# Will this change to a Trainium2 kernel pass its check?

The kernel runs 3 model parts in a row (persimmon, moonl, qwen317) on the 8 cores of one Trainium2 chip. It is written with Tile and Bass and kept as a source tree under src/, which a build step joins into one file. The check builds it, runs it in the instruction-level simulator with the race detector on, and compares the outputs with a reference. The source before the change passes.

## The change

~~~diff
--- a/src/common/job.py
+++ b/src/common/job.py
@@ -13,7 +13,7 @@
         self.early, self.late = tc.alloc_semaphore("section_open"), tc.alloc_semaphore("section_result")
         self.stream = Stream(self, depth=12)
         self.exchange = Exchange(self)
-        self._rank = None
+        self.rank_on_act, self._rank = self.act.partition_id(), None
         self.done, self.results, self.sends = None, [], 0
     @property
     def rank(self):
--- a/src/persimmon/norm_in.py
+++ b/src/persimmon/norm_in.py
@@ -1,19 +1,37 @@
 from concourse import mybir
+from src.common.flip import flip_rows
 from src.common.norms import layer_stats, part_stats
 from src.common.order import Ring, Slot, hold
 from src.persimmon.config import BLOCKS, EPS
 Op, Act = mybir.AluOpType, mybir.ActivationFunctionType
-ON_ACT = (1, 2, 3, 4, 5)
+ROWS = 48
+ON_ACT = (2, 5, 8, 11, 14)
 def columns(job, landed):
     m = job.mem
     job.touch(m.norm_cols16, m.norm_cols)
     hold(job.dve, landed)
-    job.norm_cols_ready = job.V.tick(job.dve.tensor_copy(m.norm_cols[:], m.norm_cols16[:, 0, :]))
+    job.norm_cols_ready = job.V.tick(job.dve.tensor_copy(m.norm_cols[:], m.norm_cols16[:]))
+def norm_own(job, arrived):
+    m, dve = job.mem, job.dve
+    x, out = m.rows1, m.normed1
+    job.touch(x, out, m.room)
+    hold(dve, *arrived)
+    last = part_stats(job, [(i, x[:, 512 * i : 512 * i + 512]) for i in range(4)], m.room[:ROWS, :])
+    mean, scale, ready = layer_stats(job, last, EPS, m.room[:ROWS, :])
+    hold(dve, ready)
+    return job.V.tick(dve.tensor_scalar(out[:], x[:], mean, scale, Op.subtract, Op.mult))
+def flip(job, src, rows, out, normed, banks):
+    m = job.mem
+    job.touch(src, m.norm_cols)
+    hold(job.dve, job.norm_cols_ready)
+    hold(job.act, job.norm_cols_ready)
+    block = lambda k: src[:].rearrange("p (c k) -> p k c", k=BLOCKS)[:, k, :]
+    gain, bias = (lambda k: m.norm_cols[:, 0, k : k + 1]), (lambda k: m.norm_cols[:, 1, k : k + 1])
+    return flip_rows(job, block, rows, BLOCKS, banks, out, gain, bias, (normed, job.tables_ready))
 class Entry:
     def __init__(self, job):
         m = job.mem
-        self.job, self.rooms, self.rows = job, Ring([Slot(m.room), Slot(m.room2)]), Ring([Slot(m.normed0), Slot(m.normed1)])
-        self.tile, self.flipped = {}, {}
+        self.job, self.rooms, self.tile, self.flipped = job, Ring([Slot(m.room2), Slot(m.room_b)]), {}, {}
     def stats(self, t):
         job, room, x = self.job, self.rooms.next(), getattr(self.job.mem, f"input{t}")
         job.touch(room.t, x)
@@ -24,35 +42,31 @@
         self.tile[t] = x, room, layer_stats(self.job, last, EPS, room.t[:])
     def norm(self, t):
         job, act, dve = self.job, self.job.act, self.job.dve
-        (x, room, (mean, scale, ready)), rows = self.tile[t], self.rows.next()
-        job.touch(rows.t)
-        if t in ON_ACT:
-            shift = room.t[:, 28:29]
-            hold(dve, ready)
-            shifted = job.V.tick(dve.tensor_scalar(shift, mean, scale, -1.0, Op.mult, Op.mult))
-            hold(act, shifted, rows.free)
-            room.free = job.A.tick(act.activation(rows.t[:], x[:], Act.Identity, bias=shift, scale=scale))
+        x, room, (mean, scale, ready) = self.tile[t]
+        hold(dve, ready)
+        if t:
+            shifted = job.V.tick(dve.tensor_scalar(room.t[:, 28:29], mean, scale, -1.0, Op.mult, Op.mult))
+            hold(act, shifted)
+            room.free = job.A.tick(act.activation(x[:], x[:], Act.Identity, bias=room.t[:, 28:29], scale=scale))
         else:
-            hold(dve, ready, rows.free)
-            room.free = job.V.tick(dve.tensor_scalar(rows.t[:], x[:], mean, scale, Op.subtract, Op.mult))
-        self.tile[t] = rows, room.free
+            room.free = job.V.tick(dve.tensor_scalar(x[:], x[:], mean, scale, Op.subtract, Op.mult))
     def flip(self, t, banks):
-        job, m, (rows, normed) = self.job, self.job.mem, self.tile[t]
-        pe, dve, half = job.pe, job.dve, BLOCKS // 2
-        job.touch(m.norm_cols, m.hT, m.table16, rows.t)
-        blocks, self.flipped[t] = rows.t[:].rearrange("p (c k) -> p k c", k=BLOCKS), []
-        hold(pe, normed, job.tables_ready)
-        for i, bank in enumerate(banks):
-            job.touch(bank.pair)
-            hold(pe, bank.free)
-            for k in range(half):
-                last = pe.transpose(bank.b16[:, 128 * k : 128 * k + 128], blocks[:, half * i + k, :], job.ident)
-            rows.free = job.P.tick(last)
-            hold(dve, rows.free, job.norm_cols_ready)
-            gain = m.norm_cols[:, half * i : half * i + half].unsqueeze(2).broadcast_to([128, half, 128])
-            out = m.hT[:, half * i : half * i + half, 128 * t : 128 * t + 128]
-            src = bank.b16.rearrange("p (k i) -> p k i", k=half)
-            bank.free = job.V.tick(dve.tensor_tensor(out, src, gain, Op.mult))
-            self.flipped[t] += [bank.free] * half
-        return rows.free
+        job, (x, room, _) = self.job, self.tile[t]
+        job.touch(job.mem.hT)
+        out = job.mem.hT[:, :, 128 * t : 128 * t + 128]
+        marks, _ = flip(job, x, 128, out, room.free, banks)
+        self.flipped[t] = [marks[0]] * (BLOCKS // 2) + [marks[1]] * (BLOCKS // 2)
+def arrange(job):
+    m, marks = job.mem, []
+    src = m.first1
+    job.touch(m.hT)
+    for k in range(BLOCKS):
+        dst = m.hT[:, k, 384:].rearrange("p (t r i) -> p r t i", t=3, r=8)
+        part = src[:, :, k, :].rearrange("p r (t i) -> p r t i", i=16)
+        if k in ON_ACT:
+            marks.append(job.A.tick(job.act.activation(dst, part, Act.Copy)))
+        else:
+            marks.append(job.V.tick(job.dve.tensor_copy(dst, part)))
+    job.result([src], [marks[-1], marks[-2]])
+    return marks
 
--- a/src/persimmon/opening.py
+++ b/src/persimmon/opening.py
@@ -1,47 +1,50 @@
 from src.common import norms, tables
 from src.common.stream import Batch
-from src.persimmon import norm_in, plan, qkv
-from src.persimmon.rotate import Rotation, clear, ones, spread_gains
+from src.persimmon import norm_in, plan
+from src.persimmon.qkv import project
+from src.persimmon.rotate import Rotation, clear, spread_rows
 from src.persimmon.rotate import tables as turn_tables
 class Opening:
     def __init__(self, job):
         m = self.mem = job.mem
         self.job, job.x_marks, job.wqkv_marks = job, [], [[], []]
+        batches = [Batch(job, engine, f"own_rows{half}") for half, engine in enumerate((job.sp, job.act))]
+        plan.load_own_rows(job, 1, batches[1])
         plan.load_tile(job, 0)
         plan.load_projections(job, 0)
         plan.load_tile(job, 1)
         plan.load_projections(job, 1)
-        for t in range(2, 6):
-            plan.load_tile(job, t)
+        plan.load_tile(job, 2)
+        plan.load_own_rows(job, 0, batches[0])
+        self.own = [[b.landed()] for b in batches]
+        columns, self.rows, self.angles = (Batch(job, job.act, f"{n}_landed") for n in ("columns", "rows", "angles"))
         tables.load(job)
-        columns, self.rows, self.angles = (Batch(job, job.act, f"{n}_landed") for n in ("columns", "rows", "angles"))
         plan.load_norm_columns(job, columns)
         plan.load_rows(job, self.rows, self.angles)
-        plan.load_own_rows(job)
-        plan.load_weights(job)
         job.act.preload_act_table_set("natural_log_exp_and_others")
         norms.constants(job)
-        tables.cast(job)
-        job.columns_landed = columns.landed()
-        norm_in.columns(job, job.columns_landed)
-        ones(job)
         job.v_marks, job.qkT_marks = [None] * 6, [None] * 6
         clear(job)
-        self.entry, self.rotation, self.sets, self.full = norm_in.Entry(job), Rotation(job), {}, {}
+        normed = norm_in.norm_own(job, self.own[1])
+        tables.cast(job)
+        norm_in.columns(job, columns.landed())
+        job.touch(m.firstT1)
+        marks, _ = norm_in.flip(job, m.normed1, norm_in.ROWS, m.firstT1, normed, m.banks[4:6])
+        job.result([m.firstT1], marks)
     def spread(self, vectors):
         tables.vectors(self.job, vectors)
-        spread_gains(self.job, self.rows.landed(), self.angles.landed(), self.mem.banks[5])
+        spread_rows(self.job, self.rows.landed(), self.angles.landed(), self.banks(2))
         turn_tables(self.job)
+    def arrange(self):
+        marks = norm_in.arrange(self.job)
+        plan.load_weights(self.job, marks[-2:])
+        self.flipped.update(dict.fromkeys(range(3, 6), marks))
     def banks(self, t):
         return (self.mem.banks[t], self.mem.banks[3 + t]) if t < 3 else (self.mem.banks[1], self.mem.banks[3])
     def part(self, t, blocks):
-        qkv.project(self.job, t, self.entry.flipped[t], *self.banks(t), blocks)
-    def end(self, t):
-        self.full[t] = qkv.close(self.job, *self.banks(t))
+        self.full[t] = project(self.job, t, self.flipped[t], *self.banks(t), blocks)
     def quarter(self, t, i):
         self.part(t, range(4 * i, 4 * i + 4))
-        if i == 3:
-            self.end(t)
     def begin(self, t):
         self.sets[t] = self.rotation.begin(t, self.full[t], *self.banks(t))
     def measure(self, t):
@@ -51,50 +54,39 @@
     def flip(self, t, bank):
         self.rotation.flip(t, self.sets[t], self.mem.banks[bank])
     def enter(self, t):
-        return self.entry.flip(t, self.mem.banks[6:8])
+        self.entry.flip(t, self.mem.banks[6:8])
     def ready(self, t):
         self.entry.root(t)
         self.entry.norm(t)
-        if t < 5:
+        if t < 2:
             self.entry.stats(t + 1)
     def projections(self, vectors):
-        bias_banks = self.banks(2)
+        job = self.job
+        self.entry, self.rotation, self.sets, self.full = norm_in.Entry(job), Rotation(job), {}, {}
+        self.flipped = self.entry.flipped
         self.entry.stats(0)
         self.ready(0)
         self.enter(0)
         self.ready(1)
         self.part(0, range(0, 8))
-        qkv.bias_sum(self.job, *bias_banks, 0)
         self.enter(1)
         self.ready(2)
         self.part(0, range(8, 16))
-        qkv.bias_sum(self.job, *bias_banks, 1)
-        qkv.bias_terms(self.job, *bias_banks, self.rows.landed())
+        self.spread(vectors)
+        self.begin(0)
         self.part(1, range(0, 8))
         self.enter(2)
-        self.spread(vectors)
-        self.end(0)
-        self.begin(0)
-        self.ready(3)
         self.part(1, range(8, 16))
-        self.end(1)
         self.measure(0)
         self.begin(1)
         self.finish(0)
-        self.part(2, range(0, 8))
-        self.enter(3)
-        self.ready(4)
-        self.part(2, range(8, 16))
-        self.end(2)
+        self.arrange()
+        self.part(2, range(0, 16))
         self.measure(1)
         self.begin(2)
         self.finish(1)
         self.flip(0, 7)
-        tables.columns(self.job, self.mem.banks[6])
-        self.enter(4)
-        self.ready(5)
-    def last_tile(self):
-        plan.load_down(self.job, [self.enter(5)])
+        tables.columns(job, self.mem.banks[6])
     def close(self):
         plan.load_bias_rows(self.job, [self.sets[5].summed, self.sets[5].ready])
         plan.load_base(self.job, [self.full[5]])
--- a/src/persimmon/plan.py
+++ b/src/persimmon/plan.py
@@ -10,8 +10,9 @@
 VECTORS = [f"persimmon_{n}" for n in ("g_m", "b_m", "b_up")]
 def place(mem):
     put = mem.place
-    for t in range(6):
+    for t in range(3):
         put(f"input{t}", (128, 2048), BF16, 4096 * t, (0, 0))
+    put("first1", (128, 8, 16, 48), BF16, 12288, (0, 0))
     put("gathered0", (128, 8, 16, 32), BF16, 24576, (1, 4))
     put("gathered1", (128, 8, 16, 16), BF16, 32768, (1, 4))
     put("gathered2", (128, 8, 16, 48), BF16, 36864, (1, 4))
@@ -21,7 +22,7 @@
     put("wqkv", (128, 3, 16, 256), BF16, 49152, (0, 0))
     put("wup", (128, 16, 1024), BF16, 73728, (0, 4))
     put("wdn0", (128, 2, 2048), BF16, 106496, (3, 6))
-    put("wdn1", (128, 6, 2048), BF16, 114688, (0.5, 6))
+    put("wdn1", (128, 6, 2048), BF16, 114688, (0, 6))
     put("qz", (128, 4, 768), BF16, 106496, (0, 2))
     put("wo", (128, 2, 2048), BF16, 139264, (0, 2))
     put("kT", (128, 2, 768), BF16, 147456, (1, 2))
@@ -40,10 +41,10 @@
     put("head_gain", (128, 2, 64), F32, 183744, (0, 0))
     put("small_rows", (1, 896), BF16, 184256, (0, 0))
     put("norm_cols16", (128, 2, 16), BF16, 179968, (0, 0))
-    put("norm_cols", (128, 16), F32, 180032, (0, 0))
-    put("bias_terms", (33, 768), BF16, 195072, (0, 0.5))
-    put("normed0", (128, 2048), BF16, 131072, (0, 0))
-    put("normed1", (128, 2048), BF16, 135168, (0, 0))
+    put("norm_cols", (128, 2, 16), F32, 180032, (0, 0))
+    put("qkv_bias", (128, 768), BF16, 195072, (0.5, 0.5))
+    put("room_b", (128, 32), F32, 180416, (0, 0))
+    put("normed1", (48, 2048), BF16, 173056, (0, 0))
     put("table32", (128, 608), F32, 181248, (0, 0))
     put("vec_rows", (128, 128), BF16, 186048, (0, 0))
     put("base0", (49, 2048), BF16, 49152, (1, 2))
@@ -54,6 +55,7 @@
     attend.place(mem, "p_", 173056, (1, 2))
     for i in range(3):
         put(f"send{i}", (128, 2048), BF16, 181248 + 4096 * i, (1, 10))
+    put("firstT1", (128, 16, 48), BF16, 195072, (0, 0))
     put("flipped0", (128, 16, 32), BF16, 193536, (1, 4))
     put("flipped1", (128, 16, 16), BF16, 194560, (1, 4))
     put("flipped2", (128, 16, 48), BF16, 195072, (1, 4))
@@ -92,35 +94,30 @@
         at += src.shape[1]
     for j, n in enumerate(("cos", "sin")):
         angles.load(m.angles[:, j], ins[f"persimmon_{n}"].rearrange("(t p) c -> p t c", p=128))
-def load_weights(job):
+def load_weights(job, after):
     m, ins, load = job.mem, job.ins, job.stream.load
-    job.touch(m.wo, m.wup)
+    job.touch(m.wo, m.wup, m.wdn1)
     wo = ins["persimmon_w_o"].rearrange("(k p) c -> p k c", p=128)
-    job.wo_marks = [load(m.wo[:, k, :], wo[:, k, :]) for k in range(2)]
+    job.wo_marks = [load(m.wo[:, k, :], wo[:, k, :], after) for k in range(2)]
     wup = ins["persimmon_w_up"].rearrange("(k p) c -> p k c", p=128)
     job.wup_marks = [load(m.wup[:, 4 * k : 4 * k + 4, :], wup[:, 4 * k : 4 * k + 4, :]) for k in range(4)]
-def load_down(job, after):
-    m = job.mem
-    job.touch(m.wdn1)
-    wdn = job.ins["persimmon_w_down"].rearrange("(k p) c -> p k c", p=128)
-    parts = ((m.wdn1[:, 2 * k - 2 : 2 * k, :], wdn[:, 2 * k : 2 * k + 2, :]) for k in range(1, 4))
-    job.wdn_marks = [job.stream.load(dst, src, after) for dst, src in parts]
+    wdn = ins["persimmon_w_down"].rearrange("(k p) c -> p k c", p=128)
+    job.wdn_marks = [load(m.wdn1[:, 2 * k - 2 : 2 * k, :], wdn[:, 2 * k : 2 * k + 2, :]) for k in range(1, 4)]
 def load_down_rest(job, after):
     job.touch(job.mem.wdn0)
     wdn = job.ins["persimmon_w_down"].rearrange("(k p) c -> p k c", p=128)
     job.wdn_marks.append(job.stream.load(job.mem.wdn0[:], wdn[:, :2, :], after))
-def load_own_rows(job):
-    m = job.mem
-    job.touch(m.rows0, m.rows1)
-    job.own_marks = [[], []]
-    for t in range(6):
-        rows, j = getattr(m, f"rows{t // 3}"), t % 3
-        src = job.ins["persimmon_x"][bass.ds(job.rank * 16 + 128 * t, 16), :]
-        job.own_marks[t // 3].append(job.stream.load(rows[16 * j : 16 * j + 16, :], src))
+def own_rows(job, t, rank):
+    return job.ins["persimmon_x"][bass.ds(rank * 16 + 128 * t, 16), :]
+def load_own_rows(job, half, batch):
+    rows = getattr(job.mem, f"rows{half}")
+    job.touch(rows)
+    for j in range(3):
+        batch.load(rows[16 * j : 16 * j + 16, :], own_rows(job, 3 * half + j, job.rank if batch.engine is job.sp else job.rank_on_act))
 def load_base(job, after):
     m, ins = job.mem, job.ins
     job.touch(m.base0)
-    sources = [ins["persimmon_x"][bass.ds(job.rank * 16 + 128 * t, 16), :] for t in range(3)]
+    sources = [own_rows(job, t, job.rank) for t in range(3)]
     sources.append(ins["persimmon_b_o"].rearrange("(o c) -> o c", o=1))
     job.base_marks = [job.stream.load(m.base0[16 * t : 16 * t + s.shape[0], :], s, after) for t, s in enumerate(sources)]
 def load_bias_rows(job, after):
--- a/src/persimmon/program.py
+++ b/src/persimmon/program.py
@@ -3,22 +3,23 @@
 from src.persimmon import attention, middle, mlp
 from src.persimmon.opening import Opening
 def opening(job, vectors):
-    waiting = []
+    m, x, waiting = job.mem, job.exchange, []
     def step():
         done = next(steps)
         if done:
             job.result([done[1]], done[2])
             waiting.append(done[:2])
+    with x.block([m.first1[:]], sends=1):
+        with job.section():
+            first = Opening(job)
+        x.gather(m.first1[:], m.firstT1[:])
     with job.section():
-        first = Opening(job)
         first.projections(vectors)
         steps = attention.begin(job).tiles(range(6), job.send_rows)
         advance(steps, 2)
         for t in (3, 4, 5):
             for i in range(4):
                 first.quarter(t, i)
-                if (t, i) == (3, 0):
-                    first.last_tile()
                 step()
                 if i == 0:
                     first.flip(t - 2, 7)
@@ -35,9 +36,9 @@
         step()
         first.flip(5, 7)
         first.close()
-    return steps, waiting
-def attention_and_up(job, steps, waiting, begun, raised):
-    m, x, own = job.mem, job.exchange, job.own_marks
+    return first.own, steps, waiting
+def attention_and_up(job, own, steps, waiting, begun, raised):
+    m, x = job.mem, job.exchange
     received = m.numbered("recv", range(6))
     def sums(group, n, bank):
         return middle.sum_rows(job, group, own[0], Ring([m.banks[bank]]), range(n, n + 1), True)
--- a/src/persimmon/qkv.py
+++ b/src/persimmon/qkv.py
@@ -1,7 +1,5 @@
-from concourse import mybir
 from src.common.order import hold
 from src.persimmon.config import BLOCKS, COLS
-Op, Act = mybir.AluOpType, mybir.ActivationFunctionType
 def project(job, t, flipped, qk_bank, v_bank, blocks=range(BLOCKS)):
     m, pe = job.mem, job.pe
     job.touch(m.hT, m.wqkv, qk_bank.pair, v_bank.pair)
@@ -11,33 +9,8 @@
         hold(pe, flipped[k])
         if k % 8 == 0:
             hold(pe, *job.wqkv_marks[k // 8])
-        rows = m.hT[:, k, 128 * t : 128 * t + 128]
-        pe.matmul(qk_bank.f32, rows, m.wqkv[:, 0:2, k, :], start=k == 0, stop=False)
-        pe.matmul(v_bank.f32[:, :COLS], rows, m.wqkv[:, 2, k, :], start=k == 0, stop=False)
-def close(job, qk_bank, v_bank):
-    m, pe = job.mem, job.pe
-    job.touch(m.ones, m.bias_terms, qk_bank.pair, v_bank.pair)
-    hold(pe, job.bias_ready)
-    pe.matmul(qk_bank.f32, m.ones[:], m.bias_terms[:, : 2 * COLS], start=False, stop=True)
-    return job.P.tick(pe.matmul(v_bank.f32[:, :COLS], m.ones[:], m.bias_terms[:, 2 * COLS :], start=False, stop=True))
-def bias_sum(job, qk_bank, v_bank, half):
-    m, pe = job.mem, job.pe
-    job.touch(m.norm_cols16, m.wqkv, qk_bank.pair, v_bank.pair)
-    hold(pe, job.columns_landed, *job.wqkv_marks[half])
-    for k in range(8 * half, 8 * half + 8):
-        column = m.norm_cols16[:, 1, k : k + 1]
-        pe.matmul(qk_bank.f32[:1, :], column, m.wqkv[:, 0:2, k, :], start=k == 0, stop=False)
-        pe.matmul(v_bank.f32[:1, :COLS], column, m.wqkv[:, 2, k, :], start=k == 0, stop=False)
-def bias_terms(job, qk_bank, v_bank, landed):
-    m, pe, dve, act = job.mem, job.pe, job.dve, job.act
-    job.touch(m.ones, m.small_rows, m.bias_terms, qk_bank.pair, v_bank.pair)
-    hold(pe, job.ones_ready, landed)
-    pe.matmul(qk_bank.f32[:1, :], m.ones[:1, :1], m.small_rows[:, : 2 * COLS], start=False, stop=True)
-    full = job.P.tick(pe.matmul(v_bank.f32[:1, :COLS], m.ones[:1, :1], m.small_rows[:, 2 * COLS : 3 * COLS], start=False, stop=True))
-    for bank, cut in ((qk_bank, slice(0, 2 * COLS)), (v_bank, slice(2 * COLS, 3 * COLS))):
-        row, high = bank.f32[:1, : cut.stop - cut.start], m.bias_terms[0:1, cut]
-        hold(act, full, job.ones_ready)
-        copied = job.A.tick(act.activation(high, row, Act.Copy))
-        hold(dve, copied)
-        bank.free = job.bias_ready = job.V.tick(dve.tensor_tensor(m.bias_terms[32:33, cut], row, high, Op.subtract))
+        rows, first, last = m.hT[:, k, 128 * t : 128 * t + 128], k == 0, k == BLOCKS - 1
+        pe.matmul(qk_bank.f32, rows, m.wqkv[:, 0:2, k, :], start=first, stop=last)
+        end = pe.matmul(v_bank.f32[:, :COLS], rows, m.wqkv[:, 2, k, :], start=first, stop=last)
+    return job.P.tick(end)
 
--- a/src/persimmon/rotate.py
+++ b/src/persimmon/rotate.py
@@ -5,24 +5,25 @@
 Op, Act = mybir.AluOpType, mybir.ActivationFunctionType
 AX = mybir.AxisListType
 PARTS = ((slice(0, TURN), slice(TURN, 2 * TURN), -1.0), (slice(TURN, 2 * TURN), slice(0, TURN), 1.0))
-def ones(job):
-    m = job.mem
-    job.touch(m.ones, m.bias_terms)
-    job.dve.memset(m.bias_terms[:], 0.0)
+def spread_rows(job, landed, angles_landed, banks):
+    m, pe = job.mem, job.pe
+    job.touch(m.ones, m.small_rows, m.qkv_bias, m.head_gain, *(b.pair for b in banks))
     job.ones_ready = job.V.tick(job.dve.memset(m.ones[:], 1.0))
-def spread_gains(job, landed, angles_landed, bank):
-    m, pe = job.mem, job.pe
-    job.touch(m.ones, m.small_rows, m.head_gain, bank.pair)
-    hold(pe, job.ones_ready, landed, bank.free)
-    full = job.P.tick(pe.matmul(bank.f32[:, :128], m.ones[:1, :], m.small_rows[:, 768:], start=True, stop=True))
+    hold(pe, job.ones_ready, landed)
+    pe.matmul(banks[0].f32, m.ones[:1, :], m.small_rows[:, :512], start=True, stop=True)
+    full = job.P.tick(pe.matmul(banks[1].f32[:, :384], m.ones[:1, :], m.small_rows[:, 512:], start=True, stop=True))
+    hold(job.dve, full)
+    banks[0].free = job.V.tick(job.dve.tensor_copy(m.qkv_bias[:, :512], banks[0].f32))
     hold(job.act, full)
+    job.act.activation(m.qkv_bias[:, 512:], banks[1].f32[:, :256], Act.Copy)
     gains = m.head_gain[:].rearrange("p j e -> p (j e)")
-    bank.free = job.spread_mark = job.A.tick(job.act.activation(gains, bank.f32[:, :128], Act.Copy))
+    banks[1].free = job.A.tick(job.act.activation(gains, banks[1].f32[:, 256:384], Act.Copy))
+    job.spread_marks = [banks[0].free, banks[1].free]
     job.angles_landed = angles_landed
 def tables(job):
     m, pool, G = job.mem, job.pool, job.G
     job.touch(m.turn_a, m.turn_b, m.angles, m.head_gain)
-    hold(pool, job.spread_mark, job.angles_landed)
+    hold(pool, *job.spread_marks, job.angles_landed)
     cos, sin = m.angles[:, 0], m.angles[:, 1]
     for j, scale in ((0, SCALE), (1, 1.0)):
         every = lambda cut: m.head_gain[:, j, cut].unsqueeze(1).broadcast_to([128, TILES, cut.stop - cut.start])
@@ -55,14 +56,14 @@
     def begin(self, t, full, qk_bank, v_bank):
         job, m, s = self.job, self.job.mem, self.sets.next()
         dve, act, pool = job.dve, job.act, job.pool
-        job.touch(m.v, m.turn_a, m.turn_b, qk_bank.pair, v_bank.pair)
+        job.touch(m.qkv_bias, m.v, m.turn_a, m.turn_b, qk_bank.pair, v_bank.pair)
         job.touch(s.qk, s.turned, s.squares, s.crossed)
-        hold(act, full, s.summed, s.reduced)
-        qk = job.A.tick(act.activation(s.qk[:].rearrange("p h e -> p (h e)"), qk_bank.f32, Act.Copy))
-        squares = s.squares[:].rearrange("p h e -> p (h e)")
-        s.squared = qk_bank.free = job.A.tick(act.activation(squares, qk_bank.f32, Act.Square))
-        hold(dve, full)
-        v_bank.free = job.V.tick(dve.tensor_copy(m.v[:, t, :], v_bank.f32[:, :256]))
+        hold(dve, full, s.squared, s.summed, *job.spread_marks)
+        flat = s.qk[:].rearrange("p h e -> p (h e)")
+        qk = qk_bank.free = job.V.tick(dve.tensor_tensor(flat, qk_bank.f32, m.qkv_bias[:, :512], Op.add))
+        hold(act, qk, s.reduced)
+        s.squared = job.A.tick(act.activation(s.squares[:], s.qk[:], Act.Square))
+        v_bank.free = job.V.tick(dve.tensor_tensor(m.v[:, t, :], v_bank.f32[:, :256], m.qkv_bias[:, 512:], Op.add))
         job.v_marks[t] = v_bank.free
         four = lambda ap: ap.rearrange("p (j h) e -> p j h e", j=2)
         spread = lambda ap: ap.unsqueeze(2).broadcast_to([128, 2, 4, ap.shape[-1]])
@@ -83,12 +84,12 @@
         s.reduced = job.V.tick(dve.tensor_reduce(sums, s.squares[:], AX.X, Op.add))
         s.measured = inverse_root(job, scale, sums, 1.0 / HEAD, EPS, s.reduced)
     def finish(self, s):
-        job, pool = self.job, self.job.pool
+        job, dve = self.job, self.job.dve
         job.touch(s.sums, s.qkr, s.turned)
-        hold(pool, s.measured, s.summed, s.flipped)
+        hold(dve, s.measured, s.summed, s.flipped)
         out = s.qkr[:].rearrange("p (h e) -> p h e", h=8)
         spread = s.sums[:, 8:].unsqueeze(2).broadcast_to([128, 8, HEAD])
-        s.ready = job.G.tick(pool.tensor_tensor(out, s.turned[:], spread, Op.mult))
+        s.ready = job.V.tick(dve.tensor_tensor(out, s.turned[:], spread, Op.mult))
     def flip(self, t, s, bank):
         job, m, pe = self.job, self.job.mem, self.job.pe
         job.touch(m.qz, m.kT, m.table16, bank.pair, s.qkr)
~~~

## Review

The diff adds, moves or extends tiles in src/persimmon/plan.py: first1 at 12288, firstT1 at 195072, normed1 at 173056, room_b at 180416, and wdn1 lifetime from 0. Which tiles lie beside them, at what offsets and lifetimes?

~~~text
$ cat -n src/persimmon/plan.py | sed -n '1,80p'
1	import concourse.bass as bass
2	from src.common import attend
3	from src.common.arena import BF16, F32
4	EIGHT = ("core_a", "core_b", "hbm")
5	SHARDS = {
6	    **{f"persimmon_w_{n}": (None, EIGHT) for n in ("q", "k", "v", "up")},
7	    **{f"persimmon_b_{n}": (EIGHT,) for n in ("q", "k", "v", "up")},
8	    **{f"persimmon_w_{n}": (EIGHT, None) for n in ("o", "down")},
9	}
10	VECTORS = [f"persimmon_{n}" for n in ("g_m", "b_m", "b_up")]
11	def place(mem):
12	    put = mem.place
13	    for t in range(6):
14	        put(f"input{t}", (128, 2048), BF16, 4096 * t, (0, 0))
15	    put("gathered0", (128, 8, 16, 32), BF16, 24576, (1, 4))
16	    put("gathered1", (128, 8, 16, 16), BF16, 32768, (1, 4))
17	    put("gathered2", (128, 8, 16, 48), BF16, 36864, (1, 4))
18	    put("hT", (128, 16, 768), BF16, 24576, (0, 0))
19	    for i in range(6):
20	        put(f"recv{i}", (128, 2048), BF16, 4096 * i, (1, 11))
21	    put("wqkv", (128, 3, 16, 256), BF16, 49152, (0, 0))
22	    put("wup", (128, 16, 1024), BF16, 73728, (0, 4))
23	    put("wdn0", (128, 2, 2048), BF16, 106496, (3, 6))
24	    put("wdn1", (128, 6, 2048), BF16, 114688, (0.5, 6))
25	    put("qz", (128, 4, 768), BF16, 106496, (0, 2))
26	    put("wo", (128, 2, 2048), BF16, 139264, (0, 2))
27	    put("kT", (128, 2, 768), BF16, 147456, (1, 2))
28	    put("v", (128, 6, 256), BF16, 153600, (0, 2))
29	    put("hidT", (128, 8, 6, 128), BF16, 139264, (3, 6))
30	    for i in range(2):
31	        put(f"qk{i}", (128, 8, 64), F32, 156672 + 2048 * i, (0, 0))
32	        put(f"turned{i}", (128, 8, 64), F32, 160768 + 2048 * i, (0, 0))
33	        put(f"squares{i}", (128, 8, 64), F32, 164864 + 2048 * i, (0, 0))
34	        put(f"crossed{i}", (128, 8, 32), F32, 168960 + 1024 * i, (0, 0))
35	        put(f"qkr{i}", (128, 512), BF16, 171008 + 1024 * i, (0, 0))
36	        put(f"qk_sums{i}", (128, 16), F32, 180288 + 64 * i, (0, 1))
37	    put("turn_a", (128, 6, 2, 64), F32, 206432, (0.5, 0.5))
38	    put("turn_b", (128, 6, 2, 32), F32, 193536, (0.5, 0.5))
39	    put("angles", (128, 2, 6, 16), BF16, 177792, (0, 0))
40	    put("head_gain", (128, 2, 64), F32, 183744, (0, 0))
41	    put("small_rows", (1, 896), BF16, 184256, (0, 0))
42	    put("norm_cols16", (128, 2, 16), BF16, 179968, (0, 0))
43	    put("norm_cols", (128, 16), F32, 180032, (0, 0))
44	    put("bias_terms", (33, 768), BF16, 195072, (0, 0.5))
45	    put("normed0", (128, 2048), BF16, 131072, (0, 0))
46	    put("normed1", (128, 2048), BF16, 135168, (0, 0))
47	    put("table32", (128, 608), F32, 181248, (0, 0))
48	    put("vec_rows", (128, 128), BF16, 186048, (0, 0))
49	    put("base0", (49, 2048), BF16, 49152, (1, 2))
50	    put("res0", (48, 2048), F32, 156672, (1, 5))
51	    put("res1", (48, 2048), F32, 164864, (1, 7))
52	    for i in range(2):
53	        put(f"relu{i}", (128, 384), F32, 151552 + 1536 * i, (3, 4))
54	    attend.place(mem, "p_", 173056, (1, 2))
55	    for i in range(3):
56	        put(f"send{i}", (128, 2048), BF16, 181248 + 4096 * i, (1, 10))
57	    put("flipped0", (128, 16, 32), BF16, 193536, (1, 4))
58	    put("flipped1", (128, 16, 16), BF16, 194560, (1, 4))
59	    put("flipped2", (128, 16, 48), BF16, 195072, (1, 4))
60	    put("rows0", (48, 2048), BF16, 196608, (0, 11))
61	    put("rows1", (48, 2048), BF16, 200704, (0, 11))
62	    for t, at in enumerate((98304, 102400, 173056, 177152, 24576, 28672)):
63	        put(f"page{t}", (128, 2048), BF16, at, (9, 9) if t < 2 else (10, 10))
64	    put("table16", (128, 608), BF16, 204800, (0, 11))
65	    put("vec_cols", (128, 128), F32, 212032, (0, 11))
66	    put("bias_rows", (33, 2048), BF16, 206432, (1, 7))
67	    put("ones", (33, 128), BF16, 211776, (0, 7))
68	    put("room", (128, 32), F32, 210528, (0, 11))
69	    put("room2", (128, 32), F32, 210656, (0, 11))
70	    put("eps", (128, 2), F32, 210784, (0, 11))
71	def load_tile(job, t):
72	    x = getattr(job.mem, f"input{t}")
73	    job.touch(x)
74	    job.x_marks.append(job.stream.load(x[:], job.ins["persimmon_x"][128 * t : 128 * t + 128, :]))
75	def load_norm_columns(job, batch):
76	    m, ins = job.mem, job.ins
77	    job.touch(m.norm_cols16)
78	    for j, n in enumerate(("g_a", "b_a")):
79	        batch.load(m.norm_cols16[:, j, :], ins[f"persimmon_{n}"].rearrange("(p k) -> p k", k=16))
80	def load_projections(job, part):
~~~

The diff puts qkv_bias and firstT1 on the same start, 195072, with lifetimes 0.5 and 0, while turn_b (line 38) ends there (193536 plus 6 x 2 x 32 x 4 = 195072). From mem.place and job.touch in the diff: where are result, section and block defined?

~~~text
$ grep -rnE 'def (touch|place|result|section|block|gather|load|landed|numbered|flip_rows|part_stats|layer_stats|inverse_root|advance|tick|hold|cast|vectors|columns|sum_rows|constants)\b' src
src/qwen317/plan.py:9:def place(mem):
src/moonl/project.py:37:    def columns(self, half, weights, blocks, source):
src/moonl/plan.py:15:def place(mem):
src/moonl/middle.py:12:def sum_rows(job, group, banks):
src/common/flip.py:4:def flip_rows(job, block, rows, blocks, banks, out, gain, bias=None, wait=(), keep=slice(None)):
src/common/arena.py:19:    def place(self, name, shape, dtype, at, phases):
src/common/arena.py:32:    def numbered(self, name, numbers):
src/common/stream.py:6:    def load(self, dst, src, after=()):
src/common/stream.py:17:    def load(self, dst, src):
src/common/stream.py:20:    def landed(self):
src/common/tables.py:10:def load(job):
src/common/tables.py:21:def cast(job):
src/common/tables.py:35:def vectors(job, names):
src/common/tables.py:45:def columns(job, bank):
src/common/order.py:8:    def tick(self, inst):
src/common/order.py:14:def hold(engine, *marks):
src/common/exchange.py:10:    def block(self, buffers, sends):
src/common/exchange.py:21:    def gather(self, dst, src):
src/common/job.py:24:    def section(self):
src/common/job.py:35:    def touch(self, *tensors):
src/common/job.py:40:    def result(self, tensors, marks):
src/common/attend.py:6:def place(mem, prefix, at, phases):
src/common/attend.py:12:def advance(steps, n):
src/common/norms.py:5:def constants(job):
src/common/norms.py:9:def inverse_root(job, out, src, scale, eps, ready, first=0):
src/common/norms.py:17:def part_stats(job, parts, room):
src/common/norms.py:21:def layer_stats(job, last, eps, room, first=0):
src/persimmon/norm_in.py:7:def columns(job, landed):
src/persimmon/plan.py:11:def place(mem):
src/persimmon/middle.py:16:def sum_rows(job, group, own, banks, chunks, by_act=False):
src/build.py:158:def load(name):
src/build.py:181:    def place(name):
~~~

The place lines do not show how two lifetimes on the same bytes are ordered. From job.py in the diff, where rank_on_act is added: what do section, touch and result do, and how are the semaphores section_open and section_result used?

~~~text
$ cat -n src/common/job.py | sed -n '1,70p'
1	from contextlib import contextmanager
2	from src.common.arena import Arena
3	from src.common.exchange import Exchange
4	from src.common.order import Clock, hold
5	from src.common.stream import Stream
6	class Job:
7	    def __init__(self, tc, ins, outs):
8	        self.tc, self.nc, self.ins, self.outs = tc, tc.nc, ins, outs
9	        nc = tc.nc
10	        self.pe, self.dve, self.act, self.pool, self.sp = nc.tensor, nc.vector, nc.scalar, nc.gpsimd, nc.sync
11	        self.P, self.V, self.A, self.G = (Clock(tc, f"{n}_count") for n in ("pe", "dve", "act", "pool"))
12	        self.mem = Arena(nc)
13	        self.early, self.late = tc.alloc_semaphore("section_open"), tc.alloc_semaphore("section_result")
14	        self.stream = Stream(self, depth=12)
15	        self.exchange = Exchange(self)
16	        self._rank = None
17	        self.done, self.results, self.sends = None, [], 0
18	    @property
19	    def rank(self):
20	        if self._rank is None:
21	            self._rank = self.sp.partition_id()
22	        return self._rank
23	    @contextmanager
24	    def section(self):
25	        self.done, self.results = {(self.early, 1): [], (self.late, 1): []}, []
26	        with self.tc.tile_critical(done=self.done):
27	            self.pe.nop().then_inc(self.early, 1)
28	            yield
29	            hold(self.pool, *self.results)
30	            self.pool.nop().then_inc(self.late, 1)
31	        self.done = None
32	    def send_rows(self):
33	        self.sends = self.sends % 3 + 1
34	        return getattr(self.mem, f"send{self.sends - 1}")
35	    def touch(self, *tensors):
36	        listed = self.done[self.early, 1]
37	        for t in tensors:
38	            if all(t.name != x.name for x in listed):
39	                listed.append(t[:])
40	    def result(self, tensors, marks):
41	        self.done[self.late, 1] += [t[:] for t in tensors]
42	        self.results += marks
~~~

Lines 35 to 42 list each touched tile as done at section_open, which the nop of pe raises, and each result as done at section_result, which the pool nop raises after the marks. From x.block and x.gather in program.py of the diff: what does the exchange demand of first1 and firstT1?

~~~text
$ cat -n src/common/exchange.py | sed -n '1,60p'
1	from contextlib import contextmanager
2	from concourse import mybir
3	from concourse.replica_groups import get_cc_xor_peer_info
4	CORES = 8
5	ALL = [list(range(CORES))]
6	class Exchange:
7	    def __init__(self, job):
8	        self.job, self.call, self.used = job, None, 0
9	    @contextmanager
10	    def block(self, buffers, sends):
11	        with self.job.tc.collective(replica_groups=ALL, sems=sends, shared_outs=buffers) as self.call:
12	            self.used = 0
13	            yield
14	    def send(self, dst, src, **pattern):
15	        sem = self.call.sems[self.used]
16	        self.used += 1
17	        count = self.call.remote_dma_broadcast_einops(dst, src, remote_sem=sem, **pattern)
18	        self.call.wait_inc(sem, count, acquire=[dst])
19	    def scatter(self, dst, src):
20	        self.send(dst, src, rearrange="R (S i) n -> S (R i) n")
21	    def gather(self, dst, src):
22	        self.send(dst, src, repeat="R p k i -> S p R k i")
23	    def stack_rows(self, dst, src):
24	        self.send(dst, src, repeat="R p n -> S (R p) n")
25	    def to_first(self, pages):
26	        sem = self.call.sems[self.used]
27	        self.used += 1
28	        for arm in self.job.tc.SwitchCoreId([mybir.EngineType.Pool], n=128):
29	            rank = arm.logical % CORES
30	            first = arm.logical - rank
31	            if rank:
32	                peer = get_cc_xor_peer_info(arm.logical, rank)
33	                to = dict(pid=peer.peer_pid, routing_id=peer.peer_routing_id, dma_engine_mask=peer.peer_dma_mask)
34	                for page, rows in pages:
35	                    self.call.remote_dma(page[16 * rank : 16 * rank + 16, :], rows, remote_sem=sem, **to)
36	            else:
37	                masks = [get_cc_xor_peer_info(first + r, r).peer_dma_mask for r in range(1, CORES)]
38	                count = len(pages) * sum(m.bit_count() for m in masks)
39	                self.call.wait_inc(sem, count, acquire=[page[:] for page, _ in pages])
40	    def store(self, out, pages, tiles):
41	        for t, (page, rows) in zip(tiles, pages):
42	            self.job.sp.dma_start(out[128 * t : 128 * t + 16, :], rows)
43	            self.job.sp.dma_start(out[128 * t + 16 : 128 * t + 128, :], page[16:, :])
~~~

The section code does not show what a batch on job.act or job.sp waits for. From Batch in opening.py of the diff: which engine issues each load, and what does landed return?

~~~text
$ cat -n src/common/stream.py | sed -n '1,40p'
1	from src.common.order import Mark, hold
2	class Stream:
3	    def __init__(self, job, depth):
4	        self.job, self.depth, self.count = job, depth, 0
5	        self.sems = [job.tc.alloc_semaphore(f"load{i}") for i in range(depth)]
6	    def load(self, dst, src, after=()):
7	        sp, lap, sem = self.job.sp, self.count // self.depth, self.sems[self.count % self.depth]
8	        if lap:
9	            sp.wait_ge(sem, 16 * lap)
10	        hold(sp, *after)
11	        sp.dma_start(dst, src).then_inc(sem, 16)
12	        self.count += 1
13	        return Mark(sem, 16 * lap + 16)
14	class Batch:
15	    def __init__(self, job, engine, name):
16	        self.engine, self.sem, self.count = engine, job.tc.alloc_semaphore(name), 0
17	    def load(self, dst, src):
18	        self.engine.dma_start(dst, src).then_inc(self.sem, 16)
19	        self.count += 1
20	    def landed(self):
21	        return Mark(self.sem, 16 * self.count)
~~~

The places in src/persimmon/plan.py carry lifetimes only as a pair. From Arena in src/common/arena.py: does the arena check or order tiles that lie on the same bytes, and does it hold the banks?

~~~text
$ cat -n src/common/arena.py | sed -n '1,60p'
1	from concourse import mybir
2	from src.common.order import Ring
3	F32, BF16 = mybir.dt.float32, mybir.dt.bfloat16
4	SIZE = {F32: 4, BF16: 2}
5	BASE = 16512
6	BYTES = 212736
7	class Bank:
8	    def __init__(self, pair, half):
9	        self.pair = pair
10	        self.f32 = pair[:, 512 * half : 512 * half + 512]
11	        self.b16 = self.f32.bitcast(BF16)
12	        self.free = None
13	class Arena:
14	    def __init__(self, nc):
15	        self.nc, self.placed, self.mem = nc, [], {}
16	        self.slab = nc.alloc_sbuf_tensor("slab", [128, BYTES], mybir.dt.uint8)
17	        self.pairs = [nc.alloc_psum_tensor(f"pair{i}", [128, 1024], F32) for i in range(4)]
18	        self.banks = [Bank(self.pairs[i // 2], i % 2) for i in range(8)]
19	    def place(self, name, shape, dtype, at, phases):
20	        size = SIZE[dtype]
21	        for n in shape[1:]:
22	            size *= n
23	        assert at % 32 == 0 and at + size <= BYTES, (name, at, size)
24	        for other, lo, hi, first, last in self.placed:
25	            apart = at >= hi or lo >= at + size or phases[0] > last or first > phases[1]
26	            assert apart, f"{name} at {at}+{size} meets {other} at {lo}..{hi}"
27	        self.placed.append((name, at, at + size, *phases))
28	        self.mem[name] = self.nc.alloc_sbuf_tensor_at(name, list(shape), dtype, offset=BASE + at)
29	        return self.mem[name]
30	    def __getattr__(self, name):
31	        return self.__dict__["mem"][name]
32	    def numbered(self, name, numbers):
33	        return [self.mem[f"{name}{i}"] for i in numbers]
34	    def ring(self, *numbers):
35	        return Ring(self.banks[i] for i in numbers)
~~~

Lines 24 to 26 of src/common/arena.py assert bytes and lifetimes, endpoints included; firstT1 (0, 0) and qkv_bias (0.5, 0.5) therefore share 195072 to 196608 without an assertion, and no wait comes from it. From flip_rows in the diff: which engine empties banks 4, 5, 6 and 7, and which banks does it hold for?

~~~text
$ cat -n src/common/flip.py | sed -n '1,50p'
1	from concourse import mybir
2	from src.common.order import hold
3	Op, Act = mybir.AluOpType, mybir.ActivationFunctionType
4	def flip_rows(job, block, rows, blocks, banks, out, gain, bias=None, wait=(), keep=slice(None)):
5	    pe, half, marks = job.pe, (blocks + 1) // 2, []
6	    runs = lambda ap: ap.rearrange("p (j i) -> p j i", i=16)
7	    job.touch(job.mem.table16)
8	    hold(pe, *wait)
9	    for which, bank in enumerate(banks):
10	        ks = range(half) if which == 0 else range(half, blocks)
11	        job.touch(bank.pair)
12	        hold(pe, bank.free)
13	        for at, k in enumerate(ks):
14	            last = pe.transpose(bank.b16[:, rows * at : rows * at + rows], block(k), job.ident[:rows, :rows])
15	        full = job.P.tick(last)
16	        hold(job.dve if which else job.act, full)
17	        for at, k in enumerate(ks):
18	            piece, dst = runs(bank.b16[:, rows * at : rows * at + rows])[:, keep], runs(out[:, k, :])
19	            if which == 0:
20	                last = job.act.activation(dst, piece, Act.Identity, bias=bias(k) if bias else 0.0, scale=gain(k))
21	            elif bias:
22	                last = job.dve.tensor_scalar(dst, piece, gain(k), bias(k), Op.mult, Op.add)
23	            else:
24	                last = job.dve.tensor_scalar(dst, piece, gain(k), None, Op.mult)
25	        bank.free = (job.V if which else job.A).tick(last)
26	        marks.append(bank.free)
27	    return marks, full
~~~

Lines 9 to 26 answer: bank 4 and bank 6 (first of each pair) are emptied by act, bank 5 and bank 7 by dve, with pe held on bank.free. In section 2, arrange reads first1 with no touch, and qkv_bias overwrites firstT1. From tile_critical and collective: which library lines decide what done protects?

~~~text
$ grep -rnE 'tile_critical|def collective|shared_outs|def remote_dma_broadcast_einops|def wait_inc|acquire=' lib/concourse
(library or docs, not printed)
~~~

The library grep pointed to lib/concourse/tile_rust.pyi line 849 for tile_critical, and to integration.py line 7088 for collective. From the open hazard on firstT1 and first1: does done order each listed tensor by bytes?

~~~text
$ cat -n lib/concourse/tile_rust.pyi | sed -n '846,925p'
(library or docs, not printed)
~~~

Lines 849 to 855 of that stub give only the signature of tile_critical, so they did not show what done orders. From the pages in docs: what do section entry and done wait for?

~~~text
$ grep -rnE 'done=|`done`|shared_outs|wait_inc|local_sem|source of a (send|remote)|persists|critical section' docs
(library or docs, not printed)
~~~

The docs grep pointed to 02-tile.md lines 87 and 118 to 160: sections with done share ordering with Tile, and values count from the section's entry, which answers only part. From those lines: which listed tiles delay which engines, and how is a section ordered after a collective?

~~~text
$ cat -n docs/trainium-docs/programming-models/02-tile.md | sed -n '118,168p'
(library or docs, not printed)
~~~

Lines 153 and 154 answer in part: in a section with done=, an instruction waits for earlier work on the tensors that it accesses, and at the section's edges tensors that alloc_sbuf_tensor_at placed on shared bytes under different names count as aliases. So qkv_bias over firstT1 is ordered at section edges. The rotate.py hunks move finish from pool to dve, and begin's hold on s.summed from act to dve. Do turned, squares, crossed and qk keep a wait against their readers?

~~~text
$ cat -n src/persimmon/rotate.py | sed -n '28,106p'
28	        every = lambda cut: m.head_gain[:, j, cut].unsqueeze(1).broadcast_to([128, TILES, cut.stop - cut.start])
29	        rest = slice(2 * TURN, HEAD)
30	        for to, other, sign in PARTS:
31	            pool.tensor_tensor(m.turn_a[:, :, j, to], cos, every(to), Op.mult)
32	            last = G.tick(pool.tensor_tensor(m.turn_b[:, :, j, to], sin, every(other), Op.mult))
33	            hold(pool, last)
34	            last = G.tick(pool.tensor_scalar(m.turn_b[:, :, j, to], m.turn_b[:, :, j, to], sign * scale, None, Op.mult))
35	        last = G.tick(pool.tensor_copy(m.turn_a[:, :, j, rest], every(rest)))
36	        if scale != 1.0:
37	            hold(pool, last)
38	            last = G.tick(pool.tensor_scalar(m.turn_a[:, :, j, :], m.turn_a[:, :, j, :], scale, None, Op.mult))
39	    job.turn_ready = last
40	def clear(job):
41	    m = job.mem
42	    job.touch(m.qz)
43	    for half in range(2):
44	        other = slice(64 - 64 * half, 128 - 64 * half)
45	        job.q_cleared = job.G.tick(job.pool.memset(m.qz[other, half::2, :], 0.0))
46	        hold(job.pool, job.q_cleared)
47	class Scratch:
48	    def __init__(self, m, i):
49	        self.qk, self.turned, self.squares = (getattr(m, f"{n}{i}") for n in ("qk", "turned", "squares"))
50	        self.crossed, self.qkr, self.sums = (getattr(m, f"{n}{i}") for n in ("crossed", "qkr", "qk_sums"))
51	        self.squared = self.reduced = self.summed = self.flipped = self.ready = None
52	class Rotation:
53	    def __init__(self, job):
54	        self.job, self.sets = job, Ring([Scratch(job.mem, i) for i in range(2)])
55	    def begin(self, t, full, qk_bank, v_bank):
56	        job, m, s = self.job, self.job.mem, self.sets.next()
57	        dve, act, pool = job.dve, job.act, job.pool
58	        job.touch(m.v, m.turn_a, m.turn_b, qk_bank.pair, v_bank.pair)
59	        job.touch(s.qk, s.turned, s.squares, s.crossed)
60	        hold(act, full, s.summed, s.reduced)
61	        qk = job.A.tick(act.activation(s.qk[:].rearrange("p h e -> p (h e)"), qk_bank.f32, Act.Copy))
62	        squares = s.squares[:].rearrange("p h e -> p (h e)")
63	        s.squared = qk_bank.free = job.A.tick(act.activation(squares, qk_bank.f32, Act.Square))
64	        hold(dve, full)
65	        v_bank.free = job.V.tick(dve.tensor_copy(m.v[:, t, :], v_bank.f32[:, :256]))
66	        job.v_marks[t] = v_bank.free
67	        four = lambda ap: ap.rearrange("p (j h) e -> p j h e", j=2)
68	        spread = lambda ap: ap.unsqueeze(2).broadcast_to([128, 2, 4, ap.shape[-1]])
69	        hold(pool, qk, job.turn_ready, s.ready)
70	        turned = job.G.tick(pool.tensor_tensor(four(s.turned[:]), four(s.qk[:]), spread(m.turn_a[:, t]), Op.mult))
71	        for to, other, _ in PARTS:
72	            crossed = four(s.crossed[:, :, to])
73	            last = job.G.tick(pool.tensor_tensor(crossed, four(s.qk[:, :, other]), spread(m.turn_b[:, t, :, to]), Op.mult))
74	        hold(pool, turned, last)
75	        both = s.turned[:, :, : 2 * TURN]
76	        s.summed = job.G.tick(pool.tensor_tensor(both, both, s.crossed[:], Op.add))
77	        return s
78	    def measure(self, s):
79	        job, dve = self.job, self.job.dve
80	        sums, scale = s.sums[:, :8], s.sums[:, 8:]
81	        job.touch(s.sums, s.squares)
82	        hold(dve, s.squared)
83	        s.reduced = job.V.tick(dve.tensor_reduce(sums, s.squares[:], AX.X, Op.add))
84	        s.measured = inverse_root(job, scale, sums, 1.0 / HEAD, EPS, s.reduced)
85	    def finish(self, s):
86	        job, pool = self.job, self.job.pool
87	        job.touch(s.sums, s.qkr, s.turned)
88	        hold(pool, s.measured, s.summed, s.flipped)
89	        out = s.qkr[:].rearrange("p (h e) -> p h e", h=8)
90	        spread = s.sums[:, 8:].unsqueeze(2).broadcast_to([128, 8, HEAD])
91	        s.ready = job.G.tick(pool.tensor_tensor(out, s.turned[:], spread, Op.mult))
92	    def flip(self, t, s, bank):
93	        job, m, pe = self.job, self.job.mem, self.job.pe
94	        job.touch(m.qz, m.kT, m.table16, bank.pair, s.qkr)
95	        hold(pe, s.ready, bank.free)
96	        for j in range(4):
97	            last = pe.transpose(bank.b16[:, 128 * j : 128 * j + 128], s.qkr[:, 128 * j : 128 * j + 128], job.ident)
98	        s.flipped = job.P.tick(last)
99	        hold(job.act, s.flipped)
100	        src = bank.b16[:, :512].rearrange("p (j i) -> p j i", j=4)
101	        cut = slice(128 * t, 128 * t + 128)
102	        for half in range(2):
103	            part = slice(64 * half, 64 * half + 64)
104	            job.act.activation(m.qz[part, half::2, cut], src[part, 0:2, :], Act.Copy)
105	        bank.free = job.A.tick(job.act.activation(m.kT[:, :, cut], src[:, 2:4, :], Act.Copy))
106	        job.qkT_marks[t] = bank.free
~~~

Lines 69 to 76 and the hunk of begin answer: pool holds s.ready before it overwrites turned and crossed, dve would hold s.squared and s.summed before qk, and act would hold s.reduced before squares. The project function's holds, norms.py and registers on act were not read and stay open. Does the check accept the changed kernel?

## Verdict

1. The change sends normalized rows of tiles 3 to 5 through firstT1 to first1, in a new section and collective, replaces bias_terms by a broadcast qkv_bias and moves finish to dve.
2. Placement: arena.py lines 24 to 26 compare bytes and lifetimes. first1 is 12288 to 24576, after the three inputs and before hT; wdn1 is 114688 to 139264, between qz and wo; normed1 ends at 177152, before angles at 177792; room_b starts at 180416, where qk_sums1 ends.
3. firstT1 and qkv_bias share 195072 to 196608. By 02-tile.md lines 153 and 154, in a section with done= an instruction of the body that accesses a tensor waits for what was done with that tensor before the section, and at the section's edges tensors that alloc_sbuf_tensor_at placed on shared bytes under different names are ordered like one tensor. So the first write of qkv_bias waits for the send, and arrange for first1. The result marks of arrange cover its last act and dve copies.
4. spread_rows lacks a bank.free hold. flip.py lines 16 to 25 show dve emptying bank 5, and ones_ready is a later dve tick, which pe holds.
5. Rotation: pool holds s.ready (line 69), dve holds s.squared and s.summed, act holds s.reduced. The dve finish precedes the next use of the set.
6. Layout: arrange maps rank r, tile t, row i to column 128t + 16r + i, matching own_rows; gain and bias follow (p k).
7. Own-row batches wait for the full sum of three loads. Nothing sent waits for later work, so no cycle appears.
8. Open: project's bank holds, norms.py on 48 rows, and partition_id on act outside a section. Each is likely sound.

Forecast: passes.

## The check

~~~text
tile_stack_persimmon_moonl_qwen317.py: 43 modules, 2204 lines
Relative error of output 0 in the simulator: 3.856e-03
Relative error of output 1 in the simulator: 5.332e-03
Relative error of output 2 in the simulator: 5.061e-03
1 passed
~~~

## What the pass rests on

The check passed with errors of 3.856e-03, 5.332e-03 and 5.061e-03. From job.py lines 29, 30 and 40 to 42 and the Opening hunk: the send of firstT1 follows section_result, which pool raises after the marks of the flip. Does the kernel fail when those marks are left out?

job.result([m.firstT1], marks) makes pool hold for the last act write (blocks 0 to 7, bank 4) and the last dve write (blocks 8 to 15, bank 5) before its nop raises section_result, and Tile lets the gather read firstT1 at that value. With an empty list the listed value no longer shows that firstT1 is written. pool then has just its memsets of qz ahead of the nop in the lines read, so the remote DMA should read firstT1 while act and dve still have to write it.

~~~diff
--- a/src/persimmon/opening.py
+++ b/src/persimmon/opening.py
@@ -30,7 +30,7 @@
         norm_in.columns(job, columns.landed())
         job.touch(m.firstT1)
         marks, _ = norm_in.flip(job, m.normed1, norm_in.ROWS, m.firstT1, normed, m.banks[4:6])
-        job.result([m.firstT1], marks)
+        job.result([m.firstT1], [])
     def spread(self, vectors):
         tables.vectors(self.job, vectors)
         spread_rows(self.job, self.rows.landed(), self.angles.landed(), self.banks(2))
~~~

The build should succeed and the simulated run should fail at the gather's read of firstT1, likely with a RaceCondition against the act or dve writes, otherwise with an uninitialized read.

~~~text
tile_stack_persimmon_moonl_qwen317.py: 43 modules, 2204 lines
E   concourse.bass_interp.WorkerRaceCondition: Worker process crashed during simulation: 3 (exit code 1), 4 (exit code 1)
E   Worker 3 raised bass_rust.RaceCondition: Single-core race (core 2)
E   READ(timed_kernel/firstT1_158) without proper synchronization with prior op WRITE(timed_kernel/firstT1_158) which is Activation instruction #16, but this READ is only synchronized with Activation instructions through #0.
E   Prior Instruction I-341 : ACT Activation wait:S[pe_count]>=1 out=[dt.bfloat16@timed_kernel/firstT1_158_set:[[768, 128], [1, 48]]] in=[dt.bfloat16@pair2_set:[[2048, 128], [1, 48]], dt.float32@timed_kernel/norm_cols_137_set+16:[[32, 128], [1, 1]], dt.float32@timed_kernel/norm_cols_137_set:[[32, 128], [1, 1]], 0] func=ActivationFunctionType.Identity  layer=timed_kernel
E   Current Instruction I-369 :  PL RemoteDMABroadcastHostgenTriggerAnt wait:S[monotonic_255]>=R[Pool_monotonic_255_cnt] out=[dt.bfloat16@timed_kernel/first1_99_set:[[6144, 128], [1, 6144]]] in=[dt.bfloat16@timed_kernel/firstT1_158_set:[[768, 128], [1, 768]]] contiguous_bytes=1536 remote_sem=119 remote_sem_name=collective_0_88 local_sem_update=SyncUpdate(sync_type='semaphore', id=166, ant_name='DMAHOSTGEN1_88', update_mode='sem-add-imm', update_value=16, update_reg=None) src_stride_d=0 src_stride_i=262144 src_stride_j=0 dst_stride_s=1536 dst_stride_i=262144 dst_stride_j=0 dim_i=128 dim_j=1 dst_shared=False cce=0 cce_dtype=0 replica_group_size=8 port_peer_only=False  layer=timed_kernel
E   Prior WRITE AP: PhysicalAccessPattern(ap=[[768, 128], [1, 48]], offset=0, dtype=dt.bfloat16, dynamic_ap_info=None, memref='timed_kernel/firstT1_158', memsetref='timed_kernel/firstT1_158_set', shape_register=None, bass_ap=None)
E   Current READ AP: PhysicalAccessPattern(ap=[[768, 128], [1, 768]], offset=0, dtype=dt.bfloat16, dynamic_ap_info=None, memref='timed_kernel/firstT1_158', memsetref='timed_kernel/firstT1_158_set', shape_register=None, bass_ap=None)
E   Shadow view of prior WRITE:83
E   Shadow view of current READ:311
E   Prior Instruction Traceback:
E     File "test_sim_stack_persimmon_moonl_qwen317.py", line 1161, in test_tile_stack_persimmon_moonl_qwen317
E       _rtest()
E     File "test_sim_stack_persimmon_moonl_qwen317.py", line 867, in test_tile_stack_persimmon_moonl_qwen317
E       _ret = tile_stack_persimmon_moonl_qwen317_kernel(tc, ins, outs)
E     File "src/main.py:9, in tile_stack_persimmon_moonl_qwen317_kernel
E       schedule__run(common_job__Job(tc, ins, outs))
E     File "src/schedule.py:23, in schedule__run
E       opened = persimmon_program__opening(job, schedule__VECTORS)
E     File "src/persimmon/program.py:14, in persimmon_program__opening
E       first = persimmon_opening__Opening(job)
E     File "src/persimmon/opening.py:32, in __init__
E       marks, _ = persimmon_norm_in__flip(job, m.normed1, persimmon_norm_in__ROWS, m.firstT1, normed, m.banks[4:6])
E     File "src/persimmon/norm_in.py:30, in persimmon_norm_in__flip
E       return common_flip__flip_rows(job, block, rows, persimmon_config__BLOCKS, banks, out, gain, bias, (normed, job.tables_ready))
E     File "src/common/flip.py:20, in common_flip__flip_rows
E       last = job.act.activation(dst, piece, common_flip__Act.Identity, bias=bias(k) if bias else 0.0, scale=gain(k))
E   Current Instruction Traceback:
E     File "test_sim_stack_persimmon_moonl_qwen317.py", line 1161, in test_tile_stack_persimmon_moonl_qwen317
E       _rtest()
E     File "test_sim_stack_persimmon_moonl_qwen317.py", line 867, in test_tile_stack_persimmon_moonl_qwen317
E       _ret = tile_stack_persimmon_moonl_qwen317_kernel(tc, ins, outs)
E     File "src/main.py:9, in tile_stack_persimmon_moonl_qwen317_kernel
E       schedule__run(common_job__Job(tc, ins, outs))
E     File "src/schedule.py:23, in schedule__run
E       opened = persimmon_program__opening(job, schedule__VECTORS)
E     File "src/persimmon/program.py:15, in persimmon_program__opening
E       x.gather(m.first1[:], m.firstT1[:])
E     File "src/common/exchange.py:22, in gather
E       self.send(dst, src, repeat="R p k i -> S p R k i")
E     File "src/common/exchange.py:17, in send
...
E     File "concourse/bass.py", line 830, in remote_dma_broadcast_einops
E   caused by RuntimeError: in instruction I-369: OpDebugInfo(OpDebugInfoData { op_name: None, tensorizer_id: None, filename: Some("tile_stack_persimmon_moonl_qwen317.py"), lineno: Some(83), bass_funcname: Some("common_exchange__Exchange.send"), kernel_name: Some("test_tile_stack_persimmon_moonl_qwen317:timed_kernel"), 
E   (The other workers' errors are in this exception's `raised`, and on stderr.)
1 failed
~~~

## Why

The call job.result([m.firstT1], marks) in src/persimmon/opening.py lists firstT1 at section_result and passes on the flip's act and dve marks. In src/common/job.py pool holds for these marks before its nop raises that semaphore. With an empty list of marks the run ended in a RaceCondition on core 2: the gather's remote DMA read firstT1 while synchronized with Activation instructions only through #0, and the write was #16. Both marks were left out together and the message names an act write, so the run does not isolate the dve mark; nor does it test the reuse of firstT1's bytes by qkv_bias or arrange's read of first1. In these runs the gather of firstT1 passed with its writers' marks held before section_result, and raced with both left out.

Read before the verdict: src/persimmon/plan.py:1-80, src/common/job.py:1-70, src/common/exchange.py:1-60, src/common/stream.py:1-40, src/common/arena.py:1-60, src/common/flip.py:1-50, lib/concourse/tile_rust.pyi:846-925, docs/trainium-docs/programming-models/02-tile.md:118-168, src/persimmon/rotate.py:28-106.
